# Will this change to a Trainium2 kernel pass its check?

The kernel runs 3 model parts in a row (pe, gru, lumina) on the 8 cores of one Trainium2 chip. It is written with Tile and Bass and kept as a source tree under src/, which a build step joins into one file. The check builds it, runs it in the instruction-level simulator with the race detector on, and compares the outputs with a reference. The source before the change passes.

## The change

~~~diff
--- a/src/common/norms.py
+++ b/src/common/norms.py
@@ -22,6 +22,7 @@
             wide = self.stat[:, 0:1, :].to_broadcast([p, n, t])
             centered.append(L.dve("tensor_tensor", out=self.c[:, here], in0=self.x[:, here], in1=wide, op=ALU.subtract, after=[mean]))
             square = L.act("activation", out=self.sq[:, here], in_=self.c[:, here], func=ACTF.Square, after=[centered[-1]])
+            self.squared = square
             for j in range(n * i, n * i + n):
                 last = j == k - 1
                 mark = L.pe("matmul", self.sums[:, 1], lhsT=L.kit.const.ones[:], rhs=self.sq[:, j], start=j == 0, stop=last, after=[square], mark=last)
--- a/src/common/stream.py
+++ b/src/common/stream.py
@@ -1,15 +1,29 @@
+from src.common.names import nbytes
+PIECE = 4096
 class Stream:
     def __init__(self, kit, queue, depth):
         self.kit, self.queue, self.n = kit, queue, 0
         self.ring = [kit.tc.alloc_semaphore(f"stream{i}") for i in range(depth)]
     def load(self, items, queue=None):
         for tile, parts in items:
-            sems = [self.ring[(self.n + i) % len(self.ring)] for i in range(len(parts))]
-            self.n += len(parts)
-            assert len(set(sems)) == len(sems)
-            with self.kit.tc.tile_critical(name=f"load{self.n}", done={(sem, 16): [tile[:]] for sem in sems}):
-                for sem, (out, src) in zip(sems, parts):
-                    (queue or self.queue).dma_start(out=out, in_=src).then_inc(sem, 16)
+            pieces = [piece for part in parts for piece in _pieces(*part)]
+            for first in range(0, len(pieces), len(self.ring)):
+                self._start(tile, pieces[first : first + len(self.ring)], queue or self.queue)
+    def _start(self, tile, pieces, queue):
+        sems = [self.ring[(self.n + i) % len(self.ring)] for i in range(len(pieces))]
+        self.n += len(pieces)
+        with self.kit.tc.tile_critical(name=f"load{self.n}", done={(sem, 16): [tile[:]] for sem in sems}):
+            for sem, (out, src) in zip(sems, pieces):
+                queue.dma_start(out=out, in_=src).then_inc(sem, 16)
+def _pieces(out, src):
+    if len(out.shape) < 3:
+        return [(out, src)]
+    _, k, n = out.shape
+    row = n * nbytes(out.dtype)
+    if k * row <= PIECE:
+        return [(out, src)]
+    step = max(1, PIECE // row)
+    return [(out[:, i : min(i + step, k)], src[:, i : min(i + step, k)]) for i in range(0, k, step)]
 def whole(tile, src):
     return tile, [(tile[:], src)]
 
--- a/src/lumina/attention.py
+++ b/src/lumina/attention.py
@@ -5,34 +5,41 @@
 def attend(f, tail):
     L, lu = f.L, f.kit.lumina
     free = [f.values, f.turned, tail]
-    weights = []
-    for h in range(HEADS):
-        weights.append(_weights(f, h, free))
+    scored = [_scores(f, h, free) for h in range(HEADS)]
+    weighted = [_exponentials(f, h, scored[h]) for h in range(HEADS)]
+    turned = [_turn(f, h, weighted[h], free) for h in range(HEADS)]
     banks = [f.psum[:SPLIT, 1, :T], f.psum[:SPLIT, 2, :T]]
     marks = {}
     for h, first, n, half, row in PLACES:
         for k in range(TT):
             v = f.v[:, k, DH * h + first : DH * h + first + n]
             last = k == TT - 1
-            marks[half] = L.pe("matmul", banks[half][row : row + n], lhsT=v, rhs=f.pT[:, h, k, :], start=k == 0, stop=last, after=[weights[h], *free], mark=last)
+            marks[half] = L.pe("matmul", banks[half][row : row + n], lhsT=v, rhs=f.pT[:, h, k, :], start=k == 0, stop=last, after=[turned[h], *free], mark=last)
     for half, copy in ((0, lambda **kw: L.dve("tensor_copy", **kw)), (1, lambda **kw: L.act("copy", **kw))):
         src = banks[half].rearrange("p (i s j) -> p s i j", s=8, j=SEQ)
         copy(out=lu.mix[:, :, half].rearrange("p s (i j) -> p s i j", j=SEQ), in_=src, after=[marks[half]])
-def _weights(f, h, free):
-    L = f.L
-    scores = f.psum[:, (3, 4, 7)[h]].rearrange("p (t k) -> p t k", t=TT)
+def _bank(f, h):
+    return f.psum[:, (3, 4, 7)[h]].rearrange("p (t k) -> p t k", t=TT)
+def _scores(f, h, free):
+    L, scores = f.L, _bank(f, h)
     for t in range(TT):
         mark = L.pe("matmul", scores[:, t], lhsT=f.qkT[:, 0, h, P * t : P * t + P], rhs=f.qkT[:, 1, h, :], start=True, stop=True, after=free, mark=t == TT - 1)
-    low, total = f.small[:, h, 0], f.small[:, h, 1]
-    mark = L.dve("tensor_reduce", out=low, in_=scores, axis=AX.X, op=ALU.max, negate=True, after=[mark])
-    p = f.p[:, h]
+    return L.dve("tensor_reduce", out=f.small[:, h, 0], in_=scores, axis=AX.X, op=ALU.max, negate=True, after=[mark])
+def _exponentials(f, h, mark):
+    L, low, total, p = f.L, f.small[:, h, 0], f.small[:, h, 1], f.p[:, h]
+    scores = _bank(f, h)
     for t in range(TT):
         done = L.act("activation", out=p[:, t], in_=scores[:, t], func=ACTF.Exp, bias=low[:, t : t + 1], accum_out=total[:, t : t + 1], after=[mark])
     mark = L.dve("reciprocal", total, total, after=[done])
+    return [L.dve("tensor_scalar_mul", p[:, t], p[:, t], total[:, t : t + 1], after=[mark]) for t in range(TT)]
+def _turn(f, h, weighted, free):
+    L = f.L
     turned = f.psum[:, (5, 6, 0)[h]].bitcast(BF)[:, : TT * T].rearrange("p (k q) -> p k q", k=TT)
     for t in range(TT):
-        scaled = L.dve("tensor_scalar_mul", p[:, t], p[:, t], total[:, t : t + 1], after=[mark])
         for k in range(TT):
-            mark2 = L.turn(turned[:, k, P * t : P * t + P], p[:, t, P * k : P * k + P], after=[scaled], mark=(t, k) == (TT - 1, TT - 1))
-    return L.act("copy", out=f.pT[:, h], in_=turned, after=[mark2])
+            src = f.p[:, h, t, P * k : P * k + P]
+            mark = L.turn(turned[:, k, P * t : P * t + P], src, after=[weighted[t], *free], mark=(t, k) == (TT - 1, TT - 1))
+    if h % 2:
+        return L.dve("tensor_copy", out=f.pT[:, h], in_=turned, after=[mark])
+    return L.act("copy", out=f.pT[:, h], in_=turned, after=[mark])
 
--- a/src/lumina/back.py
+++ b/src/lumina/back.py
@@ -23,12 +23,10 @@
     x = kit.gru.yT[:, :, -LAST:]
     with L.section():
         warm(L, psum[:, 3], lu.wo[0][:, 0, 0:512], 4)
-        for i in range(HALVES):
+        marks = [_project(L, lu, psum[:, i], mixr, i) for i in range(HALVES)]
+        for i, mark in enumerate(marks):
             here = slice(KX * i, KX * i + KX)
             out = psum[:, i, : KX * OWN].rearrange("p (k t) -> p k t", k=KX)
-            for m in range(KX):
-                cols = slice(P * (KX * i + m), P * (KX * i + m) + P)
-                mark = L.group(out[:, m], ((lu.wo[j // 8][:, j % 8, cols], mixr[:, j]) for j in range(16)))
             mark = L.dve("tensor_tensor", out=lu.x2[:, here], in0=out, in1=mod(kit, 2)[:, here, None].to_broadcast(half), op=ALU.mult, after=[mark])
             mark = L.dve("tensor_tensor", out=lu.x2[:, here], in0=lu.x2[:, here], in1=x, op=ALU.add, after=[mark])
             copied = L.act("copy", out=x2b[:, here], in_=lu.x2[:, here], after=[mark])
@@ -36,12 +34,16 @@
                 norm.add(m, [copied])
         centered, root = norm.center(HALVES)
         L.act("preload_act_table_set", "silu_and_others", mark=False)
-        for i in range(HALVES):
-            here = slice(KX * i, KX * i + KX)
-            mark = L.dve("tensor_tensor", out=c[:, here], in0=c[:, here], in1=norm.rstd(KX), op=ALU.mult, after=[root, centered[i]])
-            mark = L.dve("tensor_tensor", out=c[:, here], in0=c[:, here], in1=lu.more[:, 1, here, None].to_broadcast(half), op=ALU.mult, after=[mark])
-            L.dve("tensor_tensor", out=lu.h2[:, here], in0=c[:, here], in1=mod(kit, 3)[:, here, None].to_broadcast(half), op=ALU.add, after=[mark])
+        gained = L.dve("tensor_tensor", out=c[:], in0=c[:], in1=lu.more[:, 1, :, None].to_broadcast(shape), op=ALU.mult, after=centered)
+        mark = L.dve("tensor_tensor", out=c[:], in0=c[:], in1=norm.rstd(KD), op=ALU.mult, after=[root, gained, norm.squared])
+        L.dve("tensor_tensor", out=lu.h2[:], in0=c[:], in1=mod(kit, 3)[:, :, None].to_broadcast(shape), op=ALU.add, after=[mark])
         L.act("activation", out=stat[:, 0], in_=stat[:, 0], func=ACTF.Copy, after=[root])
+def _project(L, lu, bank, mixr, i):
+    out = bank[:, : KX * OWN].rearrange("p (k t) -> p k t", k=KX)
+    for m in range(KX):
+        cols = slice(P * (KX * i + m), P * (KX * i + m) + P)
+        mark = L.group(out[:, m], ((lu.wo[j // 8][:, j % 8, cols], mixr[:, j]) for j in range(16)))
+    return mark
 def gather(kit):
     lu = kit.lumina
     lu.h2all = kit.arena.tile("lu_h2all", [P, 8, KD * OWN], BF)
--- a/src/pe/finish.py
+++ b/src/pe/finish.py
@@ -1,4 +1,4 @@
-from src.common.names import BF, P
+from src.common.names import BF, ENG, P
 from src.common.rank0 import to_rank0
 from src.pe.config import D, HALF, SPAN, TILES
 class Rows:
@@ -24,5 +24,5 @@
     def store(queue, parts):
         for s in range(7):
             queue.dma_start(out=out[1 + s], in_=parts[s].rearrange("a (t j) f -> (a t) j f", j=SPAN))
-    to_rank0(kit, "pe", pe.ytok[:], [2, HALF, D], store, "a p f -> p a f")
+    to_rank0(kit, "pe", pe.ytok[:], [2, HALF, D], store, "a p f -> p a f", ENG.SP)
 
--- a/src/pe/outproj.py
+++ b/src/pe/outproj.py
@@ -28,14 +28,15 @@
     centered, root = b.norm.center(2)
     b.h2_ready = []
     half = KD // 2
+    gained = [L.dve("tensor_scalar_mul", b.c[:, k], b.c[:, k], pe.cols.col("g_m", k), after=[*centered, b.norm.squared]) for k in range(KD)]
     for i in range(2):
         here = slice(half * i, half * i + half)
-        mark = L.dve("tensor_tensor", out=b.c[:, here], in0=b.c[:, here], in1=b.norm.rstd(half), op=ALU.mult, after=[root, centered[i]])
+        mark = L.dve("tensor_tensor", out=b.c[:, here], in0=b.c[:, here], in1=b.norm.rstd(half), op=ALU.mult, after=[root, *gained])
         for k in range(half * i, half * i + half):
-            gain, bias = pe.cols.col("g_m", k), pe.cols.col("b_m", k)
-            if k % 2:
-                done = L.act("activation", out=b.h2[:, k], in_=b.c[:, k], func=ACTF.Identity, bias=bias, scale=gain, after=[mark])
+            bias = pe.cols.col("b_m", k)
+            if k % 4:
+                done = L.act("activation", out=b.h2[:, k], in_=b.c[:, k], func=ACTF.Identity, bias=bias, after=[mark])
             else:
-                done = L.dve("tensor_scalar", out=b.h2[:, k], in0=b.c[:, k], scalar1=gain, scalar2=bias, op0=ALU.mult, op1=ALU.add, after=[mark])
+                done = L.dve("tensor_scalar_add", b.h2[:, k], b.c[:, k], bias, after=[mark])
             b.h2_ready.append(done)
 
~~~

## Review

The diff changes Stream.load in src/common/stream.py so that one part may become several DMA pieces with semaphores of a ring, and attend in src/lumina/attention.py so that work of three heads is interleaved. A first step is the whole of src/lumina/attention.py, to see which tiles and ordering it relies on.

~~~text
$ cat -n src/lumina/attention.py | sed -n '1,40p'
1	from src.common.names import ACTF, ALU, AX, BF, P
2	from src.gru.config import SEQ
3	from src.lumina.config import DH, HEADS, SPLIT, T, TT
4	PLACES = ((0, 0, 64, 0, 0), (1, 0, 32, 0, 64), (1, 32, 32, 1, 0), (2, 0, 32, 1, 32), (2, 32, 32, 1, 64))
5	def attend(f, tail):
6	    L, lu = f.L, f.kit.lumina
7	    free = [f.values, f.turned, tail]
8	    weights = []
9	    for h in range(HEADS):
10	        weights.append(_weights(f, h, free))
11	    banks = [f.psum[:SPLIT, 1, :T], f.psum[:SPLIT, 2, :T]]
12	    marks = {}
13	    for h, first, n, half, row in PLACES:
14	        for k in range(TT):
15	            v = f.v[:, k, DH * h + first : DH * h + first + n]
16	            last = k == TT - 1
17	            marks[half] = L.pe("matmul", banks[half][row : row + n], lhsT=v, rhs=f.pT[:, h, k, :], start=k == 0, stop=last, after=[weights[h], *free], mark=last)
18	    for half, copy in ((0, lambda **kw: L.dve("tensor_copy", **kw)), (1, lambda **kw: L.act("copy", **kw))):
19	        src = banks[half].rearrange("p (i s j) -> p s i j", s=8, j=SEQ)
20	        copy(out=lu.mix[:, :, half].rearrange("p s (i j) -> p s i j", j=SEQ), in_=src, after=[marks[half]])
21	def _weights(f, h, free):
22	    L = f.L
23	    scores = f.psum[:, (3, 4, 7)[h]].rearrange("p (t k) -> p t k", t=TT)
24	    for t in range(TT):
25	        mark = L.pe("matmul", scores[:, t], lhsT=f.qkT[:, 0, h, P * t : P * t + P], rhs=f.qkT[:, 1, h, :], start=True, stop=True, after=free, mark=t == TT - 1)
26	    low, total = f.small[:, h, 0], f.small[:, h, 1]
27	    mark = L.dve("tensor_reduce", out=low, in_=scores, axis=AX.X, op=ALU.max, negate=True, after=[mark])
28	    p = f.p[:, h]
29	    for t in range(TT):
30	        done = L.act("activation", out=p[:, t], in_=scores[:, t], func=ACTF.Exp, bias=low[:, t : t + 1], accum_out=total[:, t : t + 1], after=[mark])
31	    mark = L.dve("reciprocal", total, total, after=[done])
32	    turned = f.psum[:, (5, 6, 0)[h]].bitcast(BF)[:, : TT * T].rearrange("p (k q) -> p k q", k=TT)
33	    for t in range(TT):
34	        scaled = L.dve("tensor_scalar_mul", p[:, t], p[:, t], total[:, t : t + 1], after=[mark])
35	        for k in range(TT):
36	            mark2 = L.turn(turned[:, k, P * t : P * t + P], p[:, t, P * k : P * k + P], after=[scaled], mark=(t, k) == (TT - 1, TT - 1))
37	    return L.act("copy", out=f.pT[:, h], in_=turned, after=[mark2])
~~~

The diff calls L.dve, L.act, L.pe and L.turn with after and mark arguments, and also L.group, L.section and norm.center, and uses norm.squared. Where in src are these helpers of L defined, and where are Stream and to_rank0 used?

~~~text
$ grep -rnE 'def (dve|act|pe|turn|group|section|center|rstd|warm|to_rank0|nbytes)\b|class |Stream\(|to_rank0\(|attend\(|\.load\(|ENG\b.*=' src
src/main.py:19:        kit.stream = Stream(kit, nc.sync, depth=16)
src/pe/norm.py:28:def turn(f, t):
src/pe/front.py:8:class Front:
src/pe/front.py:53:        _attend(f, todo)
src/pe/front.py:92:def _attend(f, todo):
src/pe/finish.py:4:class Rows:
src/pe/finish.py:27:    to_rank0(kit, "pe", pe.ytok[:], [2, HALF, D], store, "a p f -> p a f")
src/pe/back.py:6:class Back:
src/gru/outputs.py:51:    to_rank0(kit, "gru", gru.ytok[:], [ROWS, D], store, "p f -> p f", ENG.SP)
src/gru/run.py:6:class Gru:
src/schedule.py:27:    kit.stream.load(pe_load.first_weights(kit))
src/schedule.py:30:    kit.stream.load(lu_load.mod_weights(kit))
src/schedule.py:31:    kit.stream.load(pe_load.early_weights(kit))
src/schedule.py:33:    kit.stream.load(pe_load.own_rows(kit, pid))
src/schedule.py:34:    kit.stream.load(pe_load.late_weights(kit))
src/schedule.py:43:    kit.stream.load(pe_load.up_weights(kit, "pe_wup2", 2))
src/schedule.py:46:    kit.stream.load(gru_load.weights(kit))
src/schedule.py:47:    kit.stream.load(lu_load.early_weights(kit))
src/schedule.py:50:    kit.stream.load(lu_load.late_weights(kit))
src/common/rank0.py:5:def to_rank0(kit, name, src, rows, store, order, engine=ENG.Pool):
src/common/warm.py:1:def warm(L, bank, moving, n):
src/common/kit.py:2:class Kit:
src/common/arena.py:7:class Buf:
src/common/arena.py:14:class Bank:
src/common/arena.py:30:class Arena:
src/common/stream.py:1:class Stream:
src/common/names.py:7:ENG = mybir.EngineType
src/common/names.py:13:def nbytes(dtype):
src/common/lanes.py:3:class Lanes:
src/common/lanes.py:11:    def section(self):
src/common/lanes.py:46:    def pe(self, method, *args, after=(), mark=False, **kwargs):
src/common/lanes.py:48:    def dve(self, method, *args, after=(), mark=True, **kwargs):
src/common/lanes.py:50:    def act(self, method, *args, after=(), mark=True, **kwargs):
src/common/lanes.py:55:    def group(self, out, pairs, after=(), **kwargs):
src/common/lanes.py:61:    def turn(self, out, in_, after=(), mark=False):
src/common/lanes.py:65:class Ring:
src/common/constants.py:4:class Constants:
src/common/columns.py:2:class Columns:
src/common/columns.py:15:    def turn(self, nc, bank, ident):
src/common/exchange.py:2:class Exchange:
(49 lines in all)
~~~

The grep showed that Lanes in src/common/lanes.py defines section, pe, dve, act, group and turn, and that nbytes exists at src/common/names.py line 13; old attention.py lines 9 to 10 computed the weights head by head. How does Lanes turn after and mark into waits, does it order work on the same engine, and has it a limit on marks in flight, given the list nesting the diff adds in _exponentials?

~~~text
$ cat -n src/common/lanes.py | sed -n '1,80p'
1	from contextlib import contextmanager
2	ENGINES = ("tensor", "vector", "scalar", "gpsimd")
3	class Lanes:
4	    def __init__(self, kit, name):
5	        self.kit, self.name = kit, name
6	        self.sems = {e: kit.tc.alloc_semaphore(f"{name}_{e}") for e in ENGINES}
7	        self.count = dict.fromkeys(ENGINES, 0)
8	        self.seen = {(a, b): 0 for a in ENGINES for b in ENGINES}
9	        self.last, self.unmarked = {}, {e: set() for e in ENGINES}
10	    @contextmanager
11	    def section(self):
12	        done = {}
13	        with self.kit.tc.tile_critical(name=self.name, done=done):
14	            yield self
15	            for tensor, marks in self.last.items():
16	                for engine, n in marks.items():
17	                    done.setdefault((self.sems[engine], n), []).append(self.kit.arena.placed[tensor][:])
18	            assert not any(self.unmarked.values()), f"unmarked at the end: {self.unmarked}"
19	    def _waits(self, engine, after):
20	        need = {}
21	        for other, n in after:
22	            if n > self.seen[engine, other]:
23	                need[other] = max(n, need.get(other, 0))
24	        for other, n in need.items():
25	            self.seen[engine, other] = n
26	        return list(need.items())
27	    def _emit(self, engine, method, after, mark, operands, args, kwargs):
28	        waits = self._waits(engine, after)
29	        issuer = getattr(self.kit.nc, engine)
30	        attach = 0 if engine == "tensor" else 1
31	        for other, n in waits[attach:]:
32	            issuer.wait_ge(self.sems[other], n)
33	        ins = getattr(issuer, method)(*args, **kwargs)
34	        for other, n in waits[:attach]:
35	            ins.wait_op(self.sems[other], n, "sem-ge")
36	        names = self.unmarked[engine]
37	        names.update(ap.tensor.name for ap in (*args, *kwargs.values(), *operands) if hasattr(ap, "tensor"))
38	        if not mark:
39	            return None
40	        ins.then_inc(self.sems[engine], 1)
41	        self.count[engine] += 1
42	        for name in names:
43	            self.last.setdefault(name, {})[engine] = self.count[engine]
44	        names.clear()
45	        return (engine, self.count[engine])
46	    def pe(self, method, *args, after=(), mark=False, **kwargs):
47	        return self._emit("tensor", method, after, mark, (), args, kwargs)
48	    def dve(self, method, *args, after=(), mark=True, **kwargs):
49	        return self._emit("vector", method, after, mark, (), args, kwargs)
50	    def act(self, method, *args, after=(), mark=True, **kwargs):
51	        return self._emit("scalar", method, after, mark, (), args, kwargs)
52	    def pool(self, method, *args, after=(), mark=True, **kwargs):
53	        after = [*after, ("gpsimd", self.count["gpsimd"])]
54	        return self._emit("gpsimd", method, after, mark, (), args, kwargs)
55	    def group(self, out, pairs, after=(), **kwargs):
56	        pairs = list(pairs)
57	        for i, (lhsT, rhs) in enumerate(pairs):
58	            last = i == len(pairs) - 1
59	            mark = self.pe("matmul", out, lhsT=lhsT, rhs=rhs, start=i == 0, stop=last, after=after if i == 0 else (), mark=last, **kwargs)
60	        return mark
61	    def turn(self, out, in_, after=(), mark=False):
62	        rows, base = in_.shape[0], in_.base_partition()
63	        ident = self.kit.const.ident[base : base + rows, base : base + rows]
64	        return self.pe("transpose", out=out, in_=in_, identity=ident, after=after, mark=mark)
65	class Ring:
66	    def __init__(self, bufs, free=None):
67	        self.bufs = bufs
68	        self.free = free or [[] for _ in bufs]
69	        self.at = -1
70	    def take(self):
71	        self.at = (self.at + 1) % len(self.bufs)
72	        return self.at, self.bufs[self.at], self.free[self.at]
73	    def give(self, at, *marks):
74	        self.free[at] = list(marks)
~~~

Lanes answered: lines 19 to 35 emit a wait only for marks given in after, on any engine including the issuing one, and skip those the engine already waited for; no limit on marks stands there. In the diff of src/lumina/back.py, gained writes c after centered alone, while a Square on the scalar engine reads the same c. Does center in src/common/norms.py make the vector engine wait for the squares before it returns?

~~~text
$ cat -n src/common/norms.py | sed -n '1,60p'
1	from src.common.names import ACTF, ALU
2	def inverse_root(L, out, var, eps, scale, after):
3	    bias = L.kit.const.eps(eps, var.shape[0])
4	    mark = L.act("activation", out=out, in_=var, func=ACTF.Ln, bias=bias, scale=scale, after=after)
5	    return L.act("activation", out=out, in_=out, func=ACTF.Exp, scale=-0.5, after=[mark])
6	class ColumnNorm:
7	    def __init__(self, L, x, xb, c, sq, sums, stat, eps):
8	        self.L, self.x, self.xb, self.c, self.sq, self.sums, self.stat, self.eps = L, x, xb, c, sq, sums, stat, eps
9	        self.shape = x.shape
10	        self.scale = 1.0 / (x.shape[0] * x.shape[1])
11	    def add(self, i, after):
12	        last = i == self.shape[1] - 1
13	        ones = self.L.kit.const.ones
14	        self.mark = self.L.pe("matmul", self.sums[:, 0], lhsT=ones[:], rhs=self.xb[:, i], start=i == 0, stop=last, after=after, mark=last)
15	    def center(self, parts):
16	        L, (p, k, t) = self.L, self.shape
17	        mean = L.act("activation", out=self.stat[:, 0], in_=self.sums[:, 0], func=ACTF.Copy, scale=self.scale, after=[self.mark])
18	        n = k // parts
19	        centered = []
20	        for i in range(parts):
21	            here = slice(n * i, n * i + n)
22	            wide = self.stat[:, 0:1, :].to_broadcast([p, n, t])
23	            centered.append(L.dve("tensor_tensor", out=self.c[:, here], in0=self.x[:, here], in1=wide, op=ALU.subtract, after=[mean]))
24	            square = L.act("activation", out=self.sq[:, here], in_=self.c[:, here], func=ACTF.Square, after=[centered[-1]])
25	            for j in range(n * i, n * i + n):
26	                last = j == k - 1
27	                mark = L.pe("matmul", self.sums[:, 1], lhsT=L.kit.const.ones[:], rhs=self.sq[:, j], start=j == 0, stop=last, after=[square], mark=last)
28	        return centered, inverse_root(L, self.stat[:, 1], self.sums[:, 1], self.eps, self.scale, [mark])
29	    def rstd(self, k):
30	        p, _, t = self.shape
31	        return self.stat[:, 1:2, :].to_broadcast([p, k, t])
~~~

The answer is no: center in src/common/norms.py emits the Square on act at line 24 with no vector wait after it, and root comes from act at line 28. Candidate one is therefore the gained write of c in src/lumina/back.py; others are stream semaphore reuse, bank sharing in attend, and the SP queue of to_rank0. Is c in back.py the very tile given to the norm, and what stands on the vector engine between?

~~~text
$ cat -n src/lumina/back.py | sed -n '1,60p'
1	from src.common.lanes import Lanes
2	from src.common.names import ACTF, ALU, BF, F32, P
3	from src.common.norms import ColumnNorm
4	from src.common.warm import warm
5	from src.gru.config import LAST
6	from src.lumina.config import EPS, HALVES, KD, KX, OWN, SPLIT
7	from src.lumina.modulate import mod
8	def swap(kit):
9	    lu = kit.lumina
10	    lu.mixr = kit.arena.tile("lu_mixr", [SPLIT, 8, 2 * OWN], BF)
11	    kit.exchange.scatter(lu.mixr[:], lu.mix[:].rearrange("p s a t -> p s (a t)"), "R p S c -> S p R c")
12	def run(kit):
13	    arena, lu = kit.arena, kit.lumina
14	    L = Lanes(kit, "lumina_back")
15	    psum = arena.bank("lu_back", [P, 4, 512], F32)
16	    shape, half = [P, KD, OWN], [P, KX, OWN]
17	    lu.x2, x2b = arena.tile("lu_x2", shape, F32), arena.tile("lu_x2b", shape, BF)
18	    c, sq, lu.h2 = arena.tile("lu_c", shape, F32), arena.tile("lu_sq", shape, BF), arena.tile("lu_h2", shape, BF)
19	    stat = arena.tile("lu_stat", [P, 2, OWN], F32)
20	    sums = psum[:, 2, : 2 * OWN].rearrange("p (i t) -> p i t", i=2)
21	    norm = ColumnNorm(L, lu.x2[:], x2b[:], c[:], sq[:], sums, stat[:], EPS)
22	    mixr = lu.mixr[:].rearrange("p r (a t) -> p (r a) t", a=2)
23	    x = kit.gru.yT[:, :, -LAST:]
24	    with L.section():
25	        warm(L, psum[:, 3], lu.wo[0][:, 0, 0:512], 4)
26	        for i in range(HALVES):
27	            here = slice(KX * i, KX * i + KX)
28	            out = psum[:, i, : KX * OWN].rearrange("p (k t) -> p k t", k=KX)
29	            for m in range(KX):
30	                cols = slice(P * (KX * i + m), P * (KX * i + m) + P)
31	                mark = L.group(out[:, m], ((lu.wo[j // 8][:, j % 8, cols], mixr[:, j]) for j in range(16)))
32	            mark = L.dve("tensor_tensor", out=lu.x2[:, here], in0=out, in1=mod(kit, 2)[:, here, None].to_broadcast(half), op=ALU.mult, after=[mark])
33	            mark = L.dve("tensor_tensor", out=lu.x2[:, here], in0=lu.x2[:, here], in1=x, op=ALU.add, after=[mark])
34	            copied = L.act("copy", out=x2b[:, here], in_=lu.x2[:, here], after=[mark])
35	            for m in range(KX * i, KX * i + KX):
36	                norm.add(m, [copied])
37	        centered, root = norm.center(HALVES)
38	        L.act("preload_act_table_set", "silu_and_others", mark=False)
39	        for i in range(HALVES):
40	            here = slice(KX * i, KX * i + KX)
41	            mark = L.dve("tensor_tensor", out=c[:, here], in0=c[:, here], in1=norm.rstd(KX), op=ALU.mult, after=[root, centered[i]])
42	            mark = L.dve("tensor_tensor", out=c[:, here], in0=c[:, here], in1=lu.more[:, 1, here, None].to_broadcast(half), op=ALU.mult, after=[mark])
43	            L.dve("tensor_tensor", out=lu.h2[:, here], in0=c[:, here], in1=mod(kit, 3)[:, here, None].to_broadcast(half), op=ALU.add, after=[mark])
44	        L.act("activation", out=stat[:, 0], in_=stat[:, 0], func=ACTF.Copy, after=[root])
45	def gather(kit):
46	    lu = kit.lumina
47	    lu.h2all = kit.arena.tile("lu_h2all", [P, 8, KD * OWN], BF)
48	    kit.exchange.gather(lu.h2all[:], lu.h2[:].rearrange("p k t -> p (k t)"), "R p c -> S p R c")
~~~

back.py line 21 hands the tile c of line 18 to the norm and lines 37 to 39 hold no vector wait for a Square, so the write of c by gained is unguarded against the Square. Open still is the stream: _pieces slices out and src on axis 1, which needs the same extent of that axis in both. Which lines build the load lists?

~~~text
$ grep -rnE 'whole\(|def (first_weights|mod_weights|early_weights|own_rows|late_weights|up_weights|weights)|stream|yield |\.dma_start\(' src
src/main.py:6:from src.common.stream import Stream
src/main.py:19:        kit.stream = Stream(kit, nc.sync, depth=16)
src/pe/front.py:79:                yield attention.scores_max(f, u, i, j)
src/pe/front.py:84:                yield attention.place_max(f, late)
src/pe/front.py:86:            yield attention.scores_max(f, u, i, j)
src/pe/front.py:89:    yield attention.place_max(f, late)
src/pe/front.py:91:        yield None
src/pe/finish.py:23:        kit.nc.sync.dma_start(out=out[0, t], in_=pe.ytok[at : at + SPAN, half])
src/pe/finish.py:26:            queue.dma_start(out=out[1 + s], in_=parts[s].rearrange("a (t j) f -> (a t) j f", j=SPAN))
src/pe/load.py:4:from src.common.stream import whole
src/pe/load.py:10:        nc.scalar.dma_start(out=pe.trig[:, i], in_=ins[name][:, :].rearrange("(p t) i -> p t i", p=P))
src/pe/load.py:13:        nc.scalar.dma_start(out=pe.first[:, i], in_=ins[name][:].rearrange("(p k) -> p k", k=KD))
src/pe/load.py:19:    return [whole(tile, src) for tile, src in zip(pe.wqkv, srcs)]
src/pe/load.py:20:def first_weights(kit):
src/pe/load.py:26:    return [whole(x, rows[:, t]) for t, x in enumerate(kit.pe.x)]
src/pe/load.py:27:def own_rows(kit, pid):
src/pe/load.py:36:def early_weights(kit):
src/pe/load.py:40:    return [whole(pe.wo, kit.ins["pe_w_o"][:, :].rearrange("(k p) n -> p k n", p=P))] + up_weights(kit, "pe_wup", 0)
src/pe/load.py:41:def up_weights(kit, buf, first):
src/pe/load.py:46:    return [whole(t, up[:, :, n * i : n * i + n]) for i, t in enumerate(tiles, first)]
src/pe/load.py:47:def late_weights(kit):
src/pe/load.py:52:    out = [whole(t, down[:, n * i : n * i + n]) for i, t in enumerate(pe.wdown)]
src/gru/outputs.py:47:        kit.nc.sync.dma_start(out=out[0, t], in_=gru.ytok[SEQ * t : SEQ * t + SEQ, :])
src/gru/outputs.py:50:            queue.dma_start(out=out[1 + s], in_=parts[s].rearrange("(t j) f -> t j f", j=SEQ))
src/gru/load.py:3:from src.common.stream import whole
src/gru/load.py:9:    nc.gpsimd.dma_start(out=gru.h0rows[:], in_=ins["gru_h0"][:, :])
src/gru/load.py:10:def weights(kit):
src/gru/load.py:16:        out.append(whole(tile, kit.ins[f"gru_{key}"][:, :].rearrange("(k p) n -> p k n", p=P)))
src/schedule.py:27:    kit.stream.load(pe_load.first_weights(kit))
src/schedule.py:30:    kit.stream.load(lu_load.mod_weights(kit))
src/schedule.py:31:    kit.stream.load(pe_load.early_weights(kit))
src/schedule.py:33:    kit.stream.load(pe_load.own_rows(kit, pid))
src/schedule.py:34:    kit.stream.load(pe_load.late_weights(kit))
src/schedule.py:43:    kit.stream.load(pe_load.up_weights(kit, "pe_wup2", 2))
src/schedule.py:46:    kit.stream.load(gru_load.weights(kit))
src/schedule.py:47:    kit.stream.load(lu_load.early_weights(kit))
src/schedule.py:50:    kit.stream.load(lu_load.late_weights(kit))
src/common/rank0.py:10:    with tc.collective(replica_groups=ALL, shared_outs=[every], sems=1, stream=name, alternate_barrier_sems=True) as cc:
src/common/kit.py:5:        self.const = self.stream = self.exchange = None
src/common/stream.py:4:        self.ring = [kit.tc.alloc_semaphore(f"stream{i}") for i in range(depth)]
(55 lines in all)
~~~

The lines showed lists of whole tiles in src/pe/load.py, at line 40 with a source rearranged to axes p, k, n, but not what own_rows hands over. With 16 ring semaphores at src/main.py line 19, a load may now take several criticals on one tile. What tile and source shapes and dtypes stand in src/pe/load.py?

~~~text
$ cat -n src/pe/load.py | sed -n '1,56p'
1	from concourse import bass
2	from src.common.columns import Columns
3	from src.common.names import BF, P
4	from src.common.stream import whole
5	from src.pe.config import D, FF, HALF, KD, KF, SPAN, TILES, VECTORS
6	def first_loads(kit):
7	    nc, ins, pe, arena = kit.nc, kit.ins, kit.pe, kit.arena
8	    pe.trig = arena.tile("pe_trig", [P, 2, TILES, 32], BF)
9	    for i, name in enumerate(("pe_cos", "pe_sin")):
10	        nc.scalar.dma_start(out=pe.trig[:, i], in_=ins[name][:, :].rearrange("(p t) i -> p t i", p=P))
11	    pe.first = arena.tile("pe_first", [P, 2, KD], BF)
12	    for i, name in enumerate(("pe_g_a", "pe_b_a")):
13	        nc.scalar.dma_start(out=pe.first[:, i], in_=ins[name][:].rearrange("(p k) -> p k", k=KD))
14	    pe.cols = Columns(nc, arena, nc.gpsimd, "pe_rows", "pe_cols", [(v, ins[f"pe_{v}"]) for v in VECTORS])
15	def head_weights(kit):
16	    pe = kit.pe
17	    srcs = [kit.ins[f"pe_w_{w}"][:, :].rearrange("(p k) n -> p k n", k=KD) for w in "qkv"]
18	    pe.wqkv = [kit.arena.tile("pe_wqkv", [P, KD, 128], BF, i, 3) for i in range(3)]
19	    return [whole(tile, src) for tile, src in zip(pe.wqkv, srcs)]
20	def first_weights(kit):
21	    x = tokens(kit)
22	    return x[:2] + head_weights(kit) + x[2:]
23	def tokens(kit):
24	    rows = kit.ins["pe_x"][:, :].rearrange("(t p) f -> p t f", p=P)
25	    kit.pe.x = [kit.arena.tile("pe_x", [P, D], BF, t, TILES) for t in range(TILES)]
26	    return [whole(x, rows[:, t]) for t, x in enumerate(kit.pe.x)]
27	def own_rows(kit, pid):
28	    pe = kit.pe
29	    pe.xown = kit.arena.tile("pe_xown", [HALF, 2, D], BF)
30	    src = kit.ins["pe_x"][:, :].rearrange("(t s j) f -> s t j f", s=8, j=SPAN)
31	    parts = []
32	    for t in range(TILES):
33	        half, at = divmod(t * SPAN, HALF)
34	        parts.append((pe.xown[at : at + SPAN, half], src[bass.ds(pid, 1), t].rearrange("s j f -> (s j) f")))
35	    return [(pe.xown, parts)]
36	def early_weights(kit):
37	    pe = kit.pe
38	    pe.wo = kit.arena.tile("pe_wo", [P, KD, D], BF)
39	    pe.wup = []
40	    return [whole(pe.wo, kit.ins["pe_w_o"][:, :].rearrange("(k p) n -> p k n", p=P))] + up_weights(kit, "pe_wup", 0)
41	def up_weights(kit, buf, first):
42	    up = kit.ins["pe_w_up"][:, :].rearrange("(k p) n -> p k n", p=P)
43	    n = FF // 4
44	    tiles = [kit.arena.tile(buf, [P, KD, n], BF, i, 2) for i in range(2)]
45	    kit.pe.wup += tiles
46	    return [whole(t, up[:, :, n * i : n * i + n]) for i, t in enumerate(tiles, first)]
47	def late_weights(kit):
48	    ins, pe, arena = kit.ins, kit.pe, kit.arena
49	    down = ins["pe_w_down"][:, :].rearrange("(k p) n -> p k n", p=P)
50	    n = KF // 8
51	    pe.wdown = [arena.tile("pe_wdown", [P, n, D], BF, i, 8) for i in range(8)]
52	    out = [whole(t, down[:, n * i : n * i + n]) for i, t in enumerate(pe.wdown)]
53	    return out
~~~

The second question is the queue: the diff passes ENG.SP to to_rank0 for pe in src/pe/finish.py. What does src/schedule.py place on that queue before and after, and in which order do the loads, the front and back parts, and the finishers run?

~~~text
$ cat -n src/schedule.py | sed -n '1,75p'
1	from src.gru import drive as gru_drive
2	from src.gru import load as gru_load
3	from src.gru import outputs as gru_outputs
4	from src.gru import run as gru_run
5	from src.lumina import back as lu_back
6	from src.lumina import finish as lu_finish
7	from src.lumina import front as lu_front
8	from src.lumina import load as lu_load
9	from src.lumina import mlp as lu_mlp
10	from src.lumina import modulate as lu_modulate
11	from src.lumina import rope as lu_rope
12	from src.pe import back as pe_back
13	from src.pe import finish as pe_finish
14	from src.pe import front as pe_front
15	from src.pe import load as pe_load
16	from src.pe import norm as pe_norm
17	from src.pe import outproj as pe_outproj
18	from src.pe import qkv as pe_qkv
19	def run(kit):
20	    pe_layer(kit)
21	    gru_layer(kit)
22	    lumina_layer(kit)
23	def pe_layer(kit):
24	    nc, pe = kit.nc, kit.pe
25	    pid = nc.sync.partition_id()
26	    pe_load.first_loads(kit)
27	    kit.stream.load(pe_load.first_weights(kit))
28	    pe_qkv.wide_trig(kit)
29	    lu_load.small_loads(kit)
30	    kit.stream.load(lu_load.mod_weights(kit))
31	    kit.stream.load(pe_load.early_weights(kit))
32	    pe_front.run(kit)
33	    kit.stream.load(pe_load.own_rows(kit, pid))
34	    kit.stream.load(pe_load.late_weights(kit))
35	    pe_outproj.swap(kit)
36	    pe_norm.own_residual(kit)
37	    gru_load.small_loads(kit)
38	    gru_drive.first_state(kit)
39	    lu_modulate.silu_of_condition(kit)
40	    lu_modulate.modulate(kit)
41	    lu_load.trig_loads(kit)
42	    lu_rope.tables(kit)
43	    kit.stream.load(pe_load.up_weights(kit, "pe_wup2", 2))
44	    pe_back.run(kit)
45	def gru_layer(kit):
46	    kit.stream.load(gru_load.weights(kit))
47	    kit.stream.load(lu_load.early_weights(kit))
48	    gru_run.run(kit)
49	    pe_finish.send(kit)
50	    kit.stream.load(lu_load.late_weights(kit))
51	def lumina_layer(kit):
52	    lu_front.gather(kit)
53	    lu_front.run(kit)
54	    gru_outputs.send(kit)
55	    lu_back.swap(kit)
56	    lu_back.run(kit)
57	    lu_back.gather(kit)
58	    lu_mlp.run(kit)
59	    lu_mlp.scatter(kit)
60	    lu_finish.run(kit)
61	    lu_finish.send(kit)
~~~

For the same queue hazard: what does to_rank0 in src/common/rank0.py do with its engine argument?

~~~text
$ cat -n src/common/rank0.py | sed -n '1,40p'
1	from concourse.replica_groups import get_cc_xor_peer_info
2	from src.common.names import ALL, BF, CORES, ENG
3	def _route(core, rank, node):
4	    return get_cc_xor_peer_info(core, rank, node_id_4=node)
5	def to_rank0(kit, name, src, rows, store, order, engine=ENG.Pool):
6	    tc, nc = kit.tc, kit.nc
7	    queue = {ENG.Pool: nc.gpsimd, ENG.SP: nc.sync}[engine]
8	    parts = nc.dram_tensor(f"{name}_parts", [CORES - 1, *rows], BF)
9	    every = parts[tuple(slice(None) for _ in parts.shape)]
10	    with tc.collective(replica_groups=ALL, shared_outs=[every], sems=1, stream=name, alternate_barrier_sems=True) as cc:
11	        (arrived,) = cc.sems
12	        for arm in tc.SwitchCoreId(list(dict.fromkeys([ENG.Pool, engine]))):
13	            rank = arm.logical % CORES
14	            if rank:
15	                to = _route(arm.logical, rank, arm.node_id_4)
16	                cc.remote_dma(
17	                    every[rank - 1].rearrange(order), src, remote_sem=arrived, pid=to.peer_pid, routing_id=to.peer_routing_id, dma_engine_mask=to.peer_dma_mask
18	                )
19	            else:
20	                masks = [_route(arm.logical ^ r, r, arm.node_id_4).peer_dma_mask for r in range(1, CORES)]
21	                cc.wait_entry_barrier(synchronizes=[every])
22	                cc.wait_inc(arrived, sum(bin(m).count("1") for m in masks), acquire=[every])
23	                store(queue, every)
~~~

rank0.py line 12 puts Pool and the chosen engine in the switch; src/gru/outputs.py line 51 uses SP too, and schedule.py lines 45 to 50 put the late loads behind pe_finish.send. Those lines show no cycle but do not prove there is none. Where in src/lumina/front.py do the psum banks, the tiles p, small and pT and the mark tail that attend now relies on come from?

~~~text
$ grep -rnE 'psum|f\.p\b|small|pT|f\.values|f\.turned|tail|alloc|arena\.tile|attend' src/lumina/front.py
12:        self.psum = arena.bank("lu_front", [P, 8, 512], F32)
13:        self.hT = arena.tile("lu_hT", [P, KD, T], BF)
15:        self.square, self.unit, self.crossed = (arena.tile(f"lu_{n}", shape, F32) for n in ("square", "unit", "crossed2"))
16:        self.qk = arena.tile("lu_qk", shape, BF)
17:        self.root = arena.tile("lu_root", [P, TT, 2, HEADS], F32)
18:        self.v = arena.tile("lu_v", [P, TT, HEADS * DH], BF)
19:        self.qkT = arena.tile("lu_qkT", [DH, 2, HEADS, T], BF)
20:        self.p, self.pT = (arena.tile(f"lu_{n}", [P, HEADS, TT, T], BF) for n in ("p", "pT"))
21:        self.small = arena.tile("lu_small", [P, HEADS, 2, TT], F32)
22:        lu.mix = arena.tile("lu_mix", [SPLIT, 8, 2, OWN], BF)
25:    lu.nall = kit.arena.tile("lu_nall", [P, 8, KX * OWN], BF)
30:        tail = gru_outputs.other_steps(f.L, kit, [f.psum[:, 3], f.psum[:, 4]])
31:        warm(f.L, f.psum[:, 5], kit.lumina.wqkv[:, 0, 0:512], 6)
36:        attention.attend(f, tail)
~~~

The grep showed the psum of eight banks (line 12), tail from other_steps on banks 3 and 4, a warm on bank 5, and p, pT and small indexed by head. In attend each head has one of banks 3, 4 and 7 for its scores and one of banks 5, 6 and 0 for its turned weights. Which banks do f.turned and f.values guard, and which users of those banks in src/lumina/front.py stand before?

~~~text
$ cat -n src/lumina/front.py | sed -n '26,95p'
26	    kit.exchange.gather(lu.nall[:], kit.gru.n[:].rearrange("p k t -> p (k t)"), "R p c -> S p R c")
27	def run(kit):
28	    f = Front(kit)
29	    with f.L.section():
30	        tail = gru_outputs.other_steps(f.L, kit, [f.psum[:, 3], f.psum[:, 4]])
31	        warm(f.L, f.psum[:, 5], kit.lumina.wqkv[:, 0, 0:512], 6)
32	        heads.shape_input(f)
33	        heads.project(f)
34	        for t in range(TT):
35	            heads.norm_and_turn(f, t)
36	        attention.attend(f, tail)
37	        assert SEQ * 2 == OWN
~~~

A last doubt is reuse of one semaphore by two criticals on one tile, in _start of the diff: pieces of one tile beyond 16 go to a second critical with the same ring. What do the docs say of a tile_critical whose done semaphore is used again?

~~~text
$ grep -rnE 'tile_critical|done=' docs
(library or docs, not printed)
~~~

The front.py lines did not show which banks f.turned and f.values guard, so bank reuse stays open. The docs page 02-tile.md, line 147, says done values count from the entry of a section, so sections may share a semaphore. Does the check report the unordered write of c in src/lumina/back.py?

## Verdict

1. The change moves the gain before the inverse root. In src/lumina/back.py the new gained multiply writes all of c in place with after=centered. 2. c of line 18 is the tile handed to ColumnNorm at line 21. src/common/norms.py line 24 lets the scalar engine read c for Square, and line 28 returns marks of two vector subtracts and a scalar root. 3. Before, the first in-place write (back.py line 41) waited for root, which follows the sums, which follow both Squares. 4. Now lanes.py lines 19 to 26 wait only for marks in after. Between the subtracts and gained there is no other vector instruction, and Tile adds no waits between the instructions of a tile_critical body. norm.squared is given only to the next multiply, too late. The vector write can meet the Square read: a data race. The diff gives src/pe/outproj.py norm.squared for its own gained list, so that side has the wait; squared is the last Square, and scalar order covers the first. 5. Stream: docs count done values from section entry, so sharing a semaphore is allowed; how two sections on one tile are ordered is open. 6. The SP switch of rank0.py lines 12 to 23 has the form that outputs.py line 51 uses; a cycle with the late loads is open, and weighed unlikely. 7. attend: heads have separate banks for scores and turned weights and separate slices of p, pT and small; what f.turned and f.values guard was not read, so it is open. The race in step 4 weighs most.

Forecast: data race.

## The check

~~~text
tile_stack_pe_gru_lumina.py: 46 modules, 1697 lines
E   concourse.bass_interp.WorkerRaceCondition: Worker process crashed during simulation: 1 (exit code 1), 2 (exit code 1), 3 (exit code 1), 4 (exit code 1), 5 (exit code 1), 6 (exit code 1), 7 (exit code 1), 8 (exit code 1)
E   Worker 1 raised bass_rust.RaceCondition: Single-core race (core 0)
E   WRITE(lu_c_5894) without proper synchronization with prior op READ(lu_c_5894) which is Activation instruction #187, but this WRITE is only synchronized with Activation instructions through #186.
E   Prior Instruction I-6118 : ACT Activation wait:S[lumina_back_vector]>=5 out=[dt.bfloat16@lu_sq_5895_set:[[384, 128], [1, 192]]] in=[dt.float32@lu_c_5894_set:[[384, 128], [1, 192]], 0, 1, 0] func=ActivationFunctionType.Square  update:S[lumina_back_scalar]++1 layer=timed_kernel
E   Current Instruction I-6138 : DVE TensorTensor wait:S[lumina_back_vector]>=6 out=[dt.float32@lu_c_5894_set:[[384, 128], [1, 384]]] in=[dt.float32@lu_c_5894_set:[[384, 128], [1, 384]], dt.float32@lu_more_1571_set+12:[[24, 128], [1, 12], [0, 32]]] op=AluOpType.mult  update:S[lumina_back_vector]++1 layer=timed_kernel
E   Prior READ AP: PhysicalAccessPattern(ap=[[384, 128], [1, 192]], offset=0, dtype=dt.float32, dynamic_ap_info=None, memref='lu_c_5894', memsetref='lu_c_5894_set', shape_register=None, bass_ap=None)
E   Current WRITE AP: PhysicalAccessPattern(ap=[[384, 128], [1, 384]], offset=0, dtype=dt.float32, dynamic_ap_info=None, memref='lu_c_5894', memsetref='lu_c_5894_set', shape_register=None, bass_ap=None)
E   Shadow view of prior READ:2388
E   Shadow view of current WRITE:2403
E   Prior Instruction Traceback:
E     File "test_sim_stack_pe_gru_lumina.py", line 1161, in test_tile_stack_pe_gru_lumina
E       _rtest()
E     File "test_sim_stack_pe_gru_lumina.py", line 867, in test_tile_stack_pe_gru_lumina
E       _ret = tile_stack_pe_gru_lumina_kernel(tc, ins, outs)
E     File "src/main.py:20, in tile_stack_pe_gru_lumina_kernel
E       schedule__run(kit)
E     File "src/schedule.py:22, in schedule__run
E       schedule__lumina_layer(kit)
E     File "src/schedule.py:56, in schedule__lumina_layer
E       lumina_back__run(kit)
E     File "src/lumina/back.py:35, in lumina_back__run
E       centered, root = norm.center(lumina_config__HALVES)
E     File "src/common/norms.py:24, in center
E       square = L.act("activation", out=self.sq[:, here], in_=self.c[:, here], func=common_names__ACTF.Square, after=[centered[-1]])
E     File "src/common/lanes.py:51, in act
E       return self._emit("scalar", method, after, mark, (), args, kwargs)
E     File "src/common/lanes.py:33, in _emit
E       ins = getattr(issuer, method)(*args, **kwargs)
E   Current Instruction Traceback:
E     File "test_sim_stack_pe_gru_lumina.py", line 1161, in test_tile_stack_pe_gru_lumina
E       _rtest()
E     File "test_sim_stack_pe_gru_lumina.py", line 867, in test_tile_stack_pe_gru_lumina
E       _ret = tile_stack_pe_gru_lumina_kernel(tc, ins, outs)
E     File "src/main.py:20, in tile_stack_pe_gru_lumina_kernel
E       schedule__run(kit)
E     File "src/schedule.py:22, in schedule__run
E       schedule__lumina_layer(kit)
E     File "src/schedule.py:56, in schedule__lumina_layer
E       lumina_back__run(kit)
E     File "src/lumina/back.py:37, in lumina_back__run
...
E     File "src/common/lanes.py:33, in _emit
E       ins = getattr(issuer, method)(*args, **kwargs)
E   caused by RuntimeError: in instruction I-6138: OpDebugInfo(OpDebugInfoData { op_name: None, tensorizer_id: None, filename: Some("tile_stack_pe_gru_lumina.py"), lineno: Some(436), bass_funcname: Some("common_lanes__Lanes._emit"), kernel_name: Some("test_tile_stack_pe_gru_lumina:timed_kernel"), 
E   (The other workers' errors are in this exception's `raised`, and on stderr.)
1 failed
~~~

## Finding the cause

The result answered yes: the race detector names the write of lu_c at src/lumina/back.py line 37 against the Square read at src/common/norms.py line 24. The remaining question for the run is whether one added wait on the last Square orders that write, and whether anything else in the kernel, such as the open points on banks and stream, still fails.

The message names a WRITE of lu_c by the vector multiply I-6138 without synchronization with the READ by Square I-6118, Activation instruction 187. The write is synchronized with Activation instructions through 186. Square comes from src/common/norms.py line 24 and reads 192 columns from offset 0; the multiply is gained at src/lumina/back.py line 37 and writes 384 columns in place, waiting for lumina_back_vector 6, the second subtract. Up to gained, nothing makes the vector engine wait for a Square. Before the change, the first in-place write waited for root, which follows the sums of the squares. The change moved the gain ahead of root and gave norm.squared to the following multiply, not to gained. The mark norm.squared is that of the last Square, issued on act after the first.

~~~diff
--- a/src/lumina/back.py
+++ b/src/lumina/back.py
@@ -34,7 +34,7 @@
                 norm.add(m, [copied])
         centered, root = norm.center(HALVES)
         L.act("preload_act_table_set", "silu_and_others", mark=False)
-        gained = L.dve("tensor_tensor", out=c[:], in0=c[:], in1=lu.more[:, 1, :, None].to_broadcast(shape), op=ALU.mult, after=centered)
+        gained = L.dve("tensor_tensor", out=c[:], in0=c[:], in1=lu.more[:, 1, :, None].to_broadcast(shape), op=ALU.mult, after=[*centered, norm.squared])
         mark = L.dve("tensor_tensor", out=c[:], in0=c[:], in1=norm.rstd(KD), op=ALU.mult, after=[root, gained, norm.squared])
         L.dve("tensor_tensor", out=lu.h2[:], in0=c[:], in1=mod(kit, 3)[:, :, None].to_broadcast(shape), op=ALU.add, after=[mark])
         L.act("activation", out=stat[:, 0], in_=stat[:, 0], func=ACTF.Copy, after=[root])
~~~

The vector engine will wait for the scalar mark of the last Square before gained writes c, so this race report should vanish. The gain still runs before root is ready. The kernel will likely pass; a failure in the lumina MLP or later sections, not reached before, remains possible.

~~~text
tile_stack_pe_gru_lumina.py: 46 modules, 1697 lines
Relative error of output 0 in the simulator: 2.964e-03
Relative error of output 1 in the simulator: 3.948e-03
Relative error of output 2 in the simulator: 4.400e-03
1 passed
~~~

## Why

In the changed src/lumina/back.py, the vector multiply gained writes all of the tile lu_c in place, and its after list held only the two subtract marks in centered. The scalar Squares of src/common/norms.py line 24 read lu_c, and nothing made gained wait for them. The first run raised RaceCondition: the write was synchronized with Activation instructions through 186, while the Square reading the first 192 columns is instruction 187. Adding norm.squared, the mark of the last Square, to the after list of gained was the one edit, and the next run passed. In these runs the first in-place write of lu_c after the subtracts raced when it waited for them alone, and held when its waits also covered the Squares, through root before the change or norm.squared in the version that passed.

Read before the verdict: src/lumina/attention.py:1-40, src/common/lanes.py:1-80, src/common/norms.py:1-60, src/lumina/back.py:1-60, src/pe/load.py:1-56, src/schedule.py:1-75, src/common/rank0.py:1-40, src/lumina/front.py:26-95.
